# Will this change to a Trainium2 kernel pass its check?

The kernel runs 3 model parts in a row (loftr, wavlm, wan) on the 8 cores of one Trainium2 chip. It is written with Tile and Bass and kept as a source tree under src/, which a build step joins into one file. The check builds it, runs it in the instruction-level simulator with the race detector on, and compares the outputs with a reference. The source before the change passes.

## The change

~~~diff
--- a/src/common/arena.py
+++ b/src/common/arena.py
@@ -32,14 +32,24 @@
     top = max(e for _, e, _ in placed)
     assert top <= SBUF_BYTES, f"the plan needs {top} bytes of a partition"
     return {b.name: s for s, _, b in placed}, top
+class Live(dict):
+    def __init__(self, bufs):
+        super().__init__()
+        self.bufs, self.stage = bufs, "start"
+    def __getitem__(self, name):
+        b = self.bufs.get(name)
+        assert b is None or at(b.first) <= at(self.stage) <= at(b.last), f"{name} in {self.stage}: planned for {b.first} ... {b.last}"
+        return super().__getitem__(name)
 class Arena:
     def __init__(self, tc, pool, psum, bufs):
         self.tc, self.pool, self.banks = tc, pool, psum
         self.bufs = {b.name: b for b in bufs}
         assert len(self.bufs) == len(bufs), "two buffers of one name"
         self.offsets, self.top = place(bufs)
+        self.live = Live(self.bufs)
     def sbuf(self, name, rows=None):
         b = self.bufs[name]
+        assert at(b.first) <= at(self.live.stage) <= at(b.last), f"{name} taken in {self.live.stage}: planned for {b.first} ... {b.last}"
         shape = [rows or b.rows, *b.shape]
         return self.pool.tile(shape, b.dtype, name=name.replace(".", "_"), tag=name, bufs=b.bufs, offset=self.offsets[name])
     def psum(self, shape, dtype=F32, kind="one"):
--- a/src/common/halves.py
+++ b/src/common/halves.py
@@ -2,14 +2,14 @@
 from src.common.types import ALU, BF16
 ROWS = 64
 HALVES = ((0, slice(0, 64)), (1, slice(64, 128)))
-def project(k, ps, lhs, rhs, bias=None):
+def project(k, ps, lhs, rhs, bias=None, stop=True):
     pairs = [([x] * 2, [rhs(i, 0), rhs(i, 1)]) for i, x in enumerate(lhs)]
     if bias:
         pick, row = bias
         pairs.insert(0, ([pick] * 2, [row(0), row(1)]))
     for i, (left, right) in enumerate(pairs):
         for h, p in HALVES:
-            k.nc.tensor.matmul(ps[p, :], left[h], right[h], start=i == 0, stop=i == len(pairs) - 1)
+            k.nc.tensor.matmul(ps[p, :], left[h], right[h], start=i == 0 and bias is not None, stop=stop and i == len(pairs) - 1)
 def stats(k, chunks, eps, name):
     nc = k.nc
     raw = k.small(name + "_raw", [128, len(chunks), nc.vector.BN_STATS_DIM])
--- a/src/common/kernel.py
+++ b/src/common/kernel.py
@@ -11,7 +11,7 @@
         self.arena = Arena(tc, pool, psum, bufs)
         self.scratch = scratch
         self.sbuf, self.psum = self.arena.sbuf, self.arena.psum
-        self.live = {}
+        self.live = self.arena.live
         self.pids = {q: q.partition_id() for q in (self.nc.sync, self.nc.scalar)}
         self.pid = self.pids[self.nc.sync]
         self.exchange = Exchange(self, exchanges)
--- a/src/common/vectors.py
+++ b/src/common/vectors.py
@@ -7,7 +7,7 @@
 SIZES = {name: sum(e[1] for e in entries) for name, entries in BANKS.items()}
 BUFS = [
     Buf("vec.rows_first", (128,), BF16, "start", "start"),
-    Buf("vec.rows_later", (128,), BF16, "start", "loftr.q"),
+    Buf("vec.rows_later", (128,), BF16, "start", "loftr.down"),
     Buf("vec.cols_first", (SIZES["first"],), F32, "start", "loftr.up"),
     Buf("vec.cols_later", (SIZES["later"],), F32, "start", "wan.end"),
 ]
--- a/src/loftr/attention.py
+++ b/src/loftr/attention.py
@@ -1,4 +1,5 @@
 from src.common.types import ACT, ALU
+from src.common.warm import NS
 from src.loftr.config import FLOOR, PAIRS, TILES, TOKENS
 def by_tile(ap):
     lead = " ".join("abcd"[: len(ap.shape) - 1])
@@ -50,6 +51,7 @@
         a.scores(unit)
     for unit in range(3, 2 * TILES):
         a.scores(unit)
+        k.warm.fill(NS)
         a.values(unit - 3)
         if unit == TILES + 2:
             a.divide(0)
--- a/src/schedule.py
+++ b/src/schedule.py
@@ -48,26 +48,26 @@
     "loftr.kv": (qkv.keys_and_values,),
     "loftr.q": (
         opened("loftr.y"), load("loftr.w_mup", "loftr.w_mdown", "wavlm.w_q", "wavlm.w_k", "wavlm.w_v", "wavlm.w_o"),
-        batch("middle", "sync", wavlm_load.gains, wan_load.memory), qkv.queries, turn_vectors, rope.tables, fill(3),
+        batch("middle", "sync", wavlm_load.gains, wan_load.memory), qkv.queries, fill(6),
     ),
     "loftr.attn": (attention.attend,),
     "loftr.out": (mlp.out_projection,),
     "loftr.up": (tables(GELU), mlp.up),
-    "loftr.down": (mlp.down, tables(LOGS), opened("wavlm.mix"), fill(6)),
+    "loftr.down": (mlp.down, tables(LOGS), opened("wavlm.mix"), turn_vectors, rope.tables, fill(3)),
     "wavlm.qkv": (load("wavlm.w_up", "wavlm.w_down", "wan.w_mod", "wan.w_ck"), wavlm_qkv.qkv, wavlm_out.load_residual),
     "wavlm.attn": (wavlm_attention.attend, mlp.output, opened("wavlm.h2"), load("wan.w_cv"), memory.columns, fill(3)),
     "wavlm.out": (wavlm_out.out_projection,),
     "wavlm.gather": (
         wavlm_out.gather_rows, opened("wavlm.parts"), load("wan.w_q", "wan.w_k", "wan.w_v"), wavlm_out.residual_rows,
-        memory.keys, tables(GELU), fill(2),
+        memory.keys, tables(GELU), fill(1),
     ),
     "wavlm.mlp": (wavlm_mlp.mlp, close, opened("wan.x")),
     "wan.mod": (tables(EXPS), mod.modulation, tables(LOGS)),
-    "wan.memory": (memory.values,),
+    "wan.memory": (fill(2),),
     "wavlm.reduce": (wavlm_mlp.reduce,),
     "wavlm.end": (),
     "wan.x": (enter.enter, opened("wan.stats"), load("wan.w_o")),
-    "wan.values": (fill(6),),
+    "wan.values": (memory.values,),
     "wan.qk": (mod.gains, wan_qkv.inputs, wan_qkv.queries_keys, rope.send_stats, enter.residual),
     "wan.v": (
         memory.scale_keys, memory.send, enter.send_output, close, load("wan.w_cq"), opened("wan.mix"),
@@ -77,7 +77,7 @@
     "wan.attn": (wan_attention.attend, wavlm_mlp.output, opened("wan.h2"), load("wan.w_co", "wan.w_up")),
     "wan.gates": (mod.gates, fill(3)),
     "wan.out": (load("wan.w_down"), wan_out.out_projection),
-    "wan.queries": (cross.queries,),
+    "wan.queries": (cross.queries, wan_out.out_residual),
     "wan.cross": (cross.cross,),
     "wan.crossout": (wan_out.cross_out,),
     "wan.gather": (wan_out.gather_rows, opened("wan.parts"), tables(GELU), fill(4)),
@@ -95,6 +95,7 @@
     ):
         k = Kernel(tc, ins, outs, pool, psum, scratch, PLAN, LOADS, EXCHANGES)
         for stage in STAGES:
+            k.live.stage = stage
             with tc.nc.named_scope(stage):
                 for work in WORK[stage]:
                     work(k)
--- a/src/wan/attention.py
+++ b/src/wan/attention.py
@@ -3,10 +3,11 @@
 from src.common.pipeline import pipelined
 from src.common.softmax import Softmax
 from src.common.types import BF16
+from src.common.warm import NS
 class Attention:
     def __init__(self, k):
         self.k, self.mix, self.soft = k, k.sbuf("wan.mix"), Softmax(k, 1, "wan_soft")
-        self.ps, self.p, self.total, self.pT = {}, {}, {}, {}
+        self.ps, self.p, self.total, self.turned, self.pT = {}, {}, {}, {}, {}
     def scores(self, u):
         k, t, (h, i) = self.k, self.k.live, divmod(u, 4)
         self.ps[u] = ps = k.psum([128, 1, 512])
@@ -22,8 +23,12 @@
             k.nc.tensor.transpose(turned[:, key, :], p[:, 0, key * 128 : (key + 1) * 128], k.consts.ident)
         if i == 0:
             self.pT[h] = k.sbuf("wan.pT")
-        copy = k.nc.vector.tensor_copy if u % 2 else k.nc.scalar.copy
-        copy(self.pT[h][:, :, i * 128 : (i + 1) * 128], turned[:])
+        self.turned[u] = turned
+        k.warm.fill(2 * NS)
+    def copy(self, u):
+        h, i = divmod(u, 4)
+        copy = self.k.nc.scalar.copy if u % 3 else self.k.nc.vector.tensor_copy
+        copy(self.pT[h][:, :, i * 128 : (i + 1) * 128], self.turned.pop(u)[:])
     def values(self, u):
         k, (h, i) = self.k, divmod(u, 4)
         if i < 3:
@@ -33,7 +38,7 @@
         k.nc.scalar.copy(self.mix[:, :, h, :], ps[:].rearrange("p (s t) -> p s t", s=8))
 def attend(k):
     a = Attention(k)
-    pipelined(8, (0, a.scores), (1, a.exponents), (2, a.turn), (4, a.values))
+    pipelined(8, (0, a.scores), (1, a.exponents), (3, a.copy), (2, a.turn), (4, a.values))
     received = k.live["wan.mix_all"][:].rearrange("p (r h) t -> p r (h t)", h=2)
     k.exchange.send(0, SWAP_COLUMNS, a.mix[:].rearrange("p s h t -> p s (h t)"), received)
     k.exchange.close()
--- a/src/wan/cross.py
+++ b/src/wan/cross.py
@@ -3,27 +3,30 @@
 from src.common.norm import inverse_root
 from src.common.pipeline import pipelined
 from src.common.softmax import Softmax
-from src.common.types import ACT, ALU, BF16
+from src.common.types import ACT, ALU, AX
+from src.common.warm import NS
 from src.wan.config import D, EPS, SCALE, TILES
-from src.wan.out import column, project, slots
+from src.wan.out import Project, chunk, column, slots
 def queries(k):
     nc, t = k.nc, k.live
     x2T, cq, t["wan.cqT"] = k.sbuf("wan.x2T"), k.sbuf("wan.cq"), k.sbuf("wan.cqT")
-    for c, copy in enumerate((nc.vector.tensor_copy, nc.scalar.copy)):
-        copy(x2T[:, c, :, :], halves.turn(k, t["wan.x2b"][:, 384 * c : 384 * c + 384], 3)[:])
     sums, gain = k.small("wan_cq_sums", [128, 2]), k.small("wan_cq_gain", [128, TILES])
     nc.vector.tensor_tensor(gain[:], k.vectors["wan_g_cqn"], k.vectors["wan_g_ckn"], ALU.mult)
-    def emit(c, ps):
-        junk, at = k.sbuf("wan.junk"), slice(384 * c, 384 * c + 384)
-        nc.vector.tensor_copy(cq[:, at], ps[:])
-        nc.scalar.activation(junk[:], ps[:], ACT.Square, accum_out=sums[:, c : c + 1])
+    project = Project(k, "cq")
+    for step, copy in enumerate((nc.scalar.copy, nc.scalar.copy)):
+        copy(x2T[:, step, :, :], halves.turn(k, t["wan.x2b"][:, chunk(step)], 3)[:])
+        lhs = [(f, column(x2T, slot)) for slot, f in slots() if slot[0] == step]
+        for c in range(2):
+            ps = project.add(c, lhs, first=step == 0, last=step == 1)
+            if step:
+                nc.vector.tensor_copy(cq[:, chunk(c)], ps[:])
+                nc.scalar.activation(k.sbuf("wan.junk")[:], ps[:], ACT.Square, accum_out=sums[:, c : c + 1])
+    for c in range(2):
         out = halves.by_half(t["wan.cqT"][:, c, :, :])
-        nc.vector.tensor_tensor(out, halves.by_half(halves.turn(k, cq[:, at], 3)[:]), halves.spread(gain[:], 6, 3 * c, 3), ALU.mult)
-    project(k, "cq", [(f, column(x2T, slot)) for slot, f in slots()], emit)
+        nc.vector.tensor_tensor(out, halves.by_half(halves.turn(k, cq[:, chunk(c)], 3)[:]), halves.spread(gain[:], 6, 3 * c, 3), ALU.mult)
     scale, ps = k.small("wan_cq_scale", [128, 1]), k.psum([128, 2])
     nc.tensor.matmul(ps[:], k.consts.pair_mean, sums[:], start=True, stop=True)
-    nc.vector.tensor_copy(sums[:], ps[:])
-    nc.vector.tensor_tensor(scale[:], sums[:, 0:1], sums[:, 1:2], ALU.add)
+    nc.vector.reduce_sum(scale[:], ps[:], axis=AX.X)
     inverse_root(k, scale[:], scale[:], EPS, 2.0 / D)
     nc.vector.tensor_scalar_mul(scale[:], scale[:], SCALE)
     t["wan.cscale"] = scale
@@ -31,7 +34,7 @@
     def __init__(self, k):
         self.k, self.soft = k, Softmax(k, 1, "wan_csoft")
         self.keys = k.live["wan.ck_all"][:].rearrange("p r h m -> p (r h) m")
-        self.ps, self.p, self.total, self.pT, self.out = {}, {}, {}, {}, {}
+        self.ps, self.p, self.total, self.turned, self.pT, self.out = {}, {}, {}, {}, {}, {}
     def heads(self, u):
         c, j = divmod(u, 3)
         return [(h, p, 6 * h + 3 * c + j, (c, j, h)) for h, p in halves.HALVES]
@@ -45,8 +48,11 @@
     def turn(self, u):
         k, p = self.k, self.p.pop(u)
         self.soft.divide(p, self.total.pop(u))
-        self.pT[u] = k.sbuf("wan.cpT")
-        k.nc.vector.tensor_copy(self.pT[u][:], halves.turn(k, p[:, 0, :], 2)[:])
+        self.turned[u] = halves.turn(k, p[:, 0, :], 2)
+        k.warm.fill(NS)
+    def copy(self, u):
+        self.pT[u] = self.k.sbuf("wan.cpT")
+        self.k.nc.scalar.copy(self.pT[u][:], self.turned.pop(u)[:])
     def values(self, u):
         k, (c, j), pT = self.k, divmod(u, 3), self.pT.pop(u)
         if j == 0:
@@ -59,5 +65,5 @@
 def cross(k):
     k.live["wan.cmix"] = k.sbuf("wan.cmix")
     a = Cross(k)
-    pipelined(6, (0, a.scores), (1, a.exponents), (2, a.turn), (3, a.values))
+    pipelined(6, (0, a.scores), (1, a.exponents), (2, a.turn), (2, a.copy), (3, a.values))
 
--- a/src/wan/out.py
+++ b/src/wan/out.py
@@ -9,35 +9,47 @@
 def column(tile, slot):
     c, j, h = slot
     return tile[:, c, j, 64 * h : 64 * h + 64]
-def project(k, name, lhs, emit):
-    w, rows, row = k.live["wan.w_" + name], k.live["wan.rows"], ROW_BIASES.index("b_" + name)
-    for c in range(2):
-        at = [slice(HALF * h + 384 * c, HALF * h + 384 * c + 384) for h in range(2)]
-        ps, bias = k.psum([128, 384]), (row_pick(k, N_ROWS, row, TOKENS), lambda h: rows[0:N_ROWS, at[h]])
-        halves.project(k, ps, [x for _, x in lhs], lambda i, h: w[:, lhs[i][0], at[h]], bias)
-        emit(c, ps)
+class Project:
+    def __init__(self, k, name):
+        self.k, self.w, self.row = k, k.live["wan.w_" + name], ROW_BIASES.index("b_" + name)
+        self.ps = [k.psum([128, 384]), k.psum([128, 384])]
+    def add(self, c, lhs, first=True, last=True):
+        k, at = self.k, [slice(HALF * h + 384 * c, HALF * h + 384 * c + 384) for h in range(2)]
+        rows = k.live["wan.rows"]
+        bias = (row_pick(k, N_ROWS, self.row, TOKENS), lambda h: rows[0:N_ROWS, at[h]]) if first else None
+        halves.project(k, self.ps[c], [x for _, x in lhs], lambda i, h: self.w[:, lhs[i][0], at[h]], bias, stop=last)
+        return self.ps[c]
+def chunk(c):
+    return slice(384 * c, 384 * c + 384)
 def out_projection(k):
     nc, t = k.nc, k.live
     t["wan.x2"], t["wan.x2b"] = x2, x2b = k.sbuf("wan.x2"), k.sbuf("wan.x2b")
-    def emit(c, ps):
-        at = slice(384 * c, 384 * c + 384)
+    project, lhs = Project(k, "o"), [(f, t["wan.mix_all"][:, f, :]) for f in range(TILES)]
+    for c in range(2):
+        at, ps = chunk(c), project.add(c, lhs)
         nc.vector.tensor_tensor(x2[:, at], ps[:], t["wan.gate2"][:, at], ALU.mult)
-        nc.vector.tensor_tensor(x2[:, at], x2[:, at], t["wan.res"][:, at], ALU.add)
-        nc.scalar.copy(x2b[:, at], x2[:, at])
-    project(k, "o", [(f, t["wan.mix_all"][:, f, :]) for f in range(TILES)], emit)
+        nc.vector.tensor_tensor(x2b[:, at], x2[:, at], t["wan.res"][:, at], ALU.add)
+def out_residual(k):
+    for c in range(2):
+        x2 = k.live["wan.x2"][:, chunk(c)]
+        k.nc.vector.tensor_tensor(x2, x2, k.live["wan.res"][:, chunk(c)], ALU.add)
 def cross_out(k):
     nc, t = k.nc, k.live
     t["wan.x3"], t["wan.x3n"] = x3, x3n = k.sbuf("wan.x3"), k.sbuf("wan.x3n")
-    at = [slice(0, 384), slice(384, 768)]
-    lhs = [(f, column(t["wan.cmix"], slot)) for slot, f in slots()]
-    project(k, "co", lhs, lambda c, ps: nc.vector.tensor_tensor(x3[:, at[c]], ps[:], t["wan.x2"][:, at[c]], ALU.add))
-    mean, rstd = halves.stats(k, [x3[:, a] for a in at], EPS, "wan_ln2")
-    for a in at:
-        normalize(k, x3n[:, a], x3[:, a], mean, rstd)
+    project = Project(k, "co")
+    for step in range(2):
+        lhs = [(f, column(t["wan.cmix"], slot)) for slot, f in slots() if slot[0] == step]
+        for c in range(2):
+            ps = project.add(c, lhs, first=step == 0, last=step == 1)
+            if step:
+                nc.vector.tensor_tensor(x3[:, chunk(c)], ps[:], t["wan.x2"][:, chunk(c)], ALU.add)
+    mean, rstd = halves.stats(k, [x3[:, chunk(c)] for c in range(2)], EPS, "wan_ln2")
+    for c in range(2):
+        normalize(k, x3n[:, chunk(c)], x3[:, chunk(c)], mean, rstd)
 def gather_rows(k):
     nc, t, h2 = k.nc, k.live, k.sbuf("wan.h2")
     for c in range(2):
-        ps, tmp = halves.turn(k, t["wan.x3n"][:, 384 * c : 384 * c + 384], 3), k.sbuf("wan.h2t")
+        ps, tmp = halves.turn(k, t["wan.x3n"][:, chunk(c)], 3), k.sbuf("wan.h2t")
         out = halves.by_half(h2[:, c, :].rearrange("p (j c) -> p j c", j=3))
         gain, bias = t["wan.gain4"][:], t["wan.mod"][:, 36:48]
         nc.vector.tensor_tensor(tmp[:], halves.by_half(ps[:]), halves.spread(gain, 6, 3 * c, 3), ALU.mult)
--- a/src/wan/plan.py
+++ b/src/wan/plan.py
@@ -4,10 +4,10 @@
 WEIGHTS = [
     Buf("wan.w_mod", (TILES, 1152), BF16, "loftr.attn", "wan.mod"),
     Buf("wan.w_ck", (TILES, 256), BF16, "loftr.down", "wavlm.gather"),
-    Buf("wan.w_cv", (TILES, 256), BF16, "loftr.down", "wan.memory"),
+    Buf("wan.w_cv", (TILES, 256), BF16, "loftr.down", "wan.values"),
     Buf("wan.w_q", (TILES, 256), BF16, "wavlm.qkv", "wan.qk"),
     Buf("wan.w_k", (TILES, 256), BF16, "wavlm.qkv", "wan.qk"),
-    Buf("wan.w_v", (TILES, 256), BF16, "wavlm.qkv", "wan.v"),
+    Buf("wan.w_v", (TILES, 256), BF16, "wavlm.qkv", "wan.rope"),
     Buf("wan.w_o", (TILES, D), BF16, "wavlm.mlp", "wan.out"),
     Buf("wan.w_cq", (TILES, D), BF16, "wan.qk", "wan.queries"),
     Buf("wan.w_co", (TILES, D), BF16, "wan.attn", "wan.crossout"),
@@ -16,9 +16,9 @@
 ]
 EARLY = [
     Buf("wan.rows", (D,), BF16, "start", "wan.reduce"),
-    Buf("wan.cos_in", (4, 64), BF16, "start", "loftr.q"),
-    Buf("wan.sin_in", (4, 64), BF16, "start", "loftr.q"),
-    Buf("wan.twice", (4, 64, 2), BF16, "start", "loftr.q", bufs=2),
+    Buf("wan.cos_in", (4, 64), BF16, "start", "loftr.down"),
+    Buf("wan.sin_in", (4, 64), BF16, "start", "loftr.down"),
+    Buf("wan.twice", (4, 64, 2), BF16, "start", "loftr.down", bufs=2),
     Buf("wan.cosT", (512,), BF16, "loftr.q", "wan.rope"),
     Buf("wan.sinT", (512,), BF16, "loftr.q", "wan.rope"),
     Buf("wan.mem", (2, D), BF16, "loftr.q", "wavlm.attn"),
@@ -34,22 +34,22 @@
     Buf("wan.cstat", (MEMORY,), F32, "wavlm.gather", "wan.x"),
     Buf("wan.cstat_all", (MEMORY,), F32, "wavlm.mlp", "wan.v"),
     Buf("wan.crk", (MEMORY,), F32, "wan.v", "wan.v"),
-    Buf("wan.ck_all", (8, 2, MEMORY), BF16, "wan.qk", "wan.cross"),
-    Buf("wan.cv_all", (8, 2, 256), BF16, "wan.qk", "wan.cross"),
+    Buf("wan.ck_all", (8, 2, MEMORY), BF16, "wan.x", "wan.cross"),
+    Buf("wan.cv_all", (8, 2, 256), BF16, "wan.x", "wan.cross"),
 ]
 SELF = [
     Buf("wan.xn", (384,), BF16, "wan.x", "wan.x"),
     Buf("wan.x", (3, 128), BF16, "wan.x", "wan.x"),
     Buf("wan.xT", (8, 6 * TOKENS), BF16, "wavlm.mlp", "wan.qk"),
-    Buf("wan.hT", (TILES, 512), BF16, "wan.qk", "wan.v"),
+    Buf("wan.hT", (TILES, 512), BF16, "wan.qk", "wan.rope"),
     Buf("wan.sq", (2, 512), BF16, "wan.qk", "wan.qk", bufs=2),
     Buf("wan.qg", (2, 512), BF16, "wan.qk", "wan.v"),
     Buf("wan.kg", (2, 512), BF16, "wan.qk", "wan.v"),
     Buf("wan.v", (4, 256), BF16, "wan.v", "wan.attn"),
     Buf("wan.stat_q", (4,), F32, "wan.qk", "wan.v"),
     Buf("wan.stat_k", (512,), F32, "wan.qk", "wan.v"),
-    Buf("wan.stat_q_all", (8, 4), F32, "wan.qk", "wan.rope"),
-    Buf("wan.stat_k_all", (512,), F32, "wan.qk", "wan.rope"),
+    Buf("wan.stat_q_all", (8, 4), F32, "wan.x", "wan.rope"),
+    Buf("wan.stat_k_all", (512,), F32, "wan.x", "wan.rope"),
     Buf("wan.rk", (512,), F32, "wan.rope", "wan.rope"),
     Buf("wan.rq", (4,), F32, "wan.rope", "wan.attn"),
     Buf("wan.t1", (512,), BF16, "wan.v", "wan.v", bufs=2),
@@ -59,10 +59,10 @@
     Buf("wan.p", (1, 512), BF16, "wan.attn", "wan.attn", bufs=3),
     Buf("wan.pT", (4, 512), BF16, "wan.attn", "wan.attn", bufs=2),
     Buf("wan.mix", (8, 2, TOKENS), BF16, "wan.attn", "wan.out"),
-    Buf("wan.mix_all", (16, TOKENS), BF16, "wan.attn", "wan.out"),
+    Buf("wan.mix_all", (16, TOKENS), BF16, "wan.v", "wan.out"),
 ]
 CROSS = [
-    Buf("wan.res", (HALF,), BF16, "wan.v", "wan.out"),
+    Buf("wan.res", (HALF,), BF16, "wan.qk", "wan.queries"),
     Buf("wan.x2", (HALF,), F32, "wan.out", "wan.crossout"),
     Buf("wan.x2b", (HALF,), BF16, "wan.out", "wan.queries"),
     Buf("wan.x2T", (2, 3, 128), BF16, "wan.queries", "wan.queries"),
@@ -76,12 +76,12 @@
     Buf("wan.x3n", (HALF,), BF16, "wan.crossout", "wan.gather"),
     Buf("wan.h2t", (3, 2, TOKENS), BF16, "wan.gather", "wan.gather", bufs=2),
     Buf("wan.h2", (2, 6 * TOKENS), BF16, "wan.gather", "wan.up"),
-    Buf("wan.h2a", (8, 6 * TOKENS), BF16, "wan.out", "wan.up"),
-    Buf("wan.h2b", (8, 6 * TOKENS), BF16, "wan.out", "wan.up"),
+    Buf("wan.h2a", (8, 6 * TOKENS), BF16, "wan.attn", "wan.up"),
+    Buf("wan.h2b", (8, 6 * TOKENS), BF16, "wan.attn", "wan.up"),
     Buf("wan.hid", (HTILES, 512), BF16, "wan.up", "wan.down"),
     Buf("wan.part", (4, D), BF16, "wan.down", "wan.reduce"),
-    Buf("wan.parts_a", (2, D), BF16, "wan.up", "wan.reduce"),
-    Buf("wan.parts_b", (2, D), BF16, "wan.up", "wan.reduce"),
+    Buf("wan.parts_a", (2, D), BF16, "wan.gather", "wan.reduce"),
+    Buf("wan.parts_b", (2, D), BF16, "wan.gather", "wan.reduce"),
     Buf("wan.last", (384,), F32, "wan.reduce", "wan.reduce", bufs=2),
     Buf("wan.y", (2, 384), BF16, "wan.reduce", "wan.end"),
     Buf("wan.y_all", (4, D), BF16, "wan.down", "wan.end"),
--- a/src/wavlm/attention.py
+++ b/src/wavlm/attention.py
@@ -2,10 +2,11 @@
 from src.common.pipeline import pipelined
 from src.common.softmax import Softmax
 from src.common.types import BF16
+from src.common.warm import NS
 class Attention:
     def __init__(self, k):
         self.k, self.mix, self.soft = k, k.sbuf("wavlm.mix"), Softmax(k, 2, "wavlm_soft")
-        self.ps, self.p, self.total, self.pT = {}, {}, {}, {}
+        self.ps, self.p, self.total, self.turned, self.pT = {}, {}, {}, {}, {}
     def scores(self, u):
         k, t, (b, i) = self.k, self.k.live, divmod(u, 2)
         self.ps[u] = ps = k.psum([128, 2, 2, 128])
@@ -25,7 +26,11 @@
                 k.nc.tensor.transpose(turned[:, key, head, :], p[:, head, key * 128 : (key + 1) * 128], k.consts.ident)
         if i == 0:
             self.pT[b] = k.sbuf("wavlm.pT")
-        k.nc.scalar.copy(self.pT[b][:, :, :, i, :], turned[:])
+        self.turned[u] = turned
+        k.warm.fill(NS)
+    def copy(self, u):
+        b, i = divmod(u, 2)
+        self.k.nc.scalar.copy(self.pT[b][:, :, :, i, :], self.turned.pop(u)[:])
     def values(self, u):
         k, (b, i) = self.k, divmod(u, 2)
         if i == 0:
@@ -38,7 +43,7 @@
             k.nc.vector.tensor_copy(out, ps[p, head, :].rearrange("p (i m) -> p i m", i=2))
 def attend(k):
     a = Attention(k)
-    pipelined(4, (0, a.scores), (1, a.exponents), (2, a.turn), (3, a.values))
+    pipelined(4, (0, a.scores), (1, a.exponents), (2, a.turn), (2, a.copy), (3, a.values))
     k.exchange.send(0, SWAP_COLUMNS, a.mix[:])
     k.exchange.close()
 
--- a/src/wavlm/plan.py
+++ b/src/wavlm/plan.py
@@ -31,7 +31,7 @@
     Buf("wavlm.part", (4, D), BF16, "wavlm.mlp", "wavlm.reduce"),
     Buf("wavlm.parts", (4, D), BF16, "wavlm.gather", "wavlm.reduce"),
     Buf("wavlm.z2", (HALF,), F32, "wavlm.reduce", "wavlm.end"),
-    Buf("wavlm.y", (HALF,), BF16, "wavlm.end", "wan.v"),
+    Buf("wavlm.y", (HALF,), BF16, "wavlm.reduce", "wan.v"),
     Buf("wavlm.y_all", (4, D), BF16, "wan.x", "wan.attn"),
 ]
 EXCHANGES = {
~~~

## Review

The diff moves turn_vectors from stage loftr.q to the end of loftr.down and stretches vec.rows_later. The question: which vectors are in each bank of src/common/vectors.py, and what does turn fill?

~~~text
$ cat -n src/common/vectors.py | sed -n '1,60p'
1	from src.common.arena import Buf
2	from src.common.types import BF16, F32
3	from src.loftr.config import COLUMN_VECTORS as LOFTR
4	from src.wan.config import COLUMN_VECTORS as WAN
5	from src.wavlm.config import COLUMN_VECTORS as WAVLM
6	BANKS = {"first": LOFTR, "later": WAVLM + WAN}
7	SIZES = {name: sum(e[1] for e in entries) for name, entries in BANKS.items()}
8	BUFS = [
9	    Buf("vec.rows_first", (128,), BF16, "start", "start"),
10	    Buf("vec.rows_later", (128,), BF16, "start", "loftr.q"),
11	    Buf("vec.cols_first", (SIZES["first"],), F32, "start", "loftr.up"),
12	    Buf("vec.cols_later", (SIZES["later"],), F32, "start", "wan.end"),
13	]
14	class Vectors:
15	    def __init__(self, k):
16	        self.k, self.at, self.banks = k, {}, {}
17	    def add(self, bank, batch):
18	        k = self.k
19	        self.banks[bank] = rows, cols = k.sbuf("vec.rows_" + bank), k.sbuf("vec.cols_" + bank)
20	        k.nc.vector.memset(rows[:], 0.0)
21	        at = 0
22	        for name, n, width, own in BANKS[bank]:
23	            src = k.ins[name]
24	            if len(src.shape) == 2:
25	                src = src.rearrange("o c -> (o c)")
26	            src = src.rearrange("(r p) -> r p", p=width)
27	            if own:
28	                src = src[own(k.pids[batch.queue], n), :]
29	            batch.add(rows, rows[at : at + n, 0:width], src)
30	            self.at[name] = (cols, at, n)
31	            at += n
32	    def turn(self, bank):
33	        nc, (rows, cols) = self.k.nc, self.banks.pop(bank)
34	        ps = self.k.psum([128, 128], BF16)
35	        nc.tensor.transpose(ps[:], rows[:], self.k.consts.ident)
36	        nc.vector.tensor_copy(cols[:], ps[:, 0 : SIZES[bank]])
37	    def __getitem__(self, name):
38	        cols, at, n = self.at[name]
39	        return cols[:, at : at + n]
~~~

Bank "first" holds the LOFTR vectors, bank "later" WAVLM and WAN; turn writes the columns, a reader of a later vector before it would meet unwritten bytes. The question: what does the whole schedule run between loftr.q and the new place of turn_vectors?

~~~text
$ cat -n src/schedule.py | sed -n '1,80p'
1	from concourse import mybir
2	from src.common import consts, vectors, warm
3	from src.common.kernel import Kernel
4	from src.common.stages import STAGES
5	from src.loftr import attention, load as loftr_load, mlp, plan as loftr_plan, qkv
6	from src.wan import attention as wan_attention, cross, enter, load as wan_load, memory, mlp as wan_mlp, mod
7	from src.wan import out as wan_out, plan as wan_plan, qkv as wan_qkv, rope
8	from src.wavlm import attention as wavlm_attention, load as wavlm_load, mlp as wavlm_mlp, out as wavlm_out
9	from src.wavlm import plan as wavlm_plan, qkv as wavlm_qkv
10	PLAN = [*consts.BUFS, *warm.BUFS, *vectors.BUFS, *loftr_plan.BUFS, *wavlm_plan.BUFS, *wan_plan.BUFS]
11	LOADS = [*loftr_load.LOADS, *wavlm_load.LOADS, *wan_load.LOADS]
12	EXCHANGES = {**loftr_plan.EXCHANGES, **wavlm_plan.EXCHANGES, **wan_plan.EXCHANGES}
13	ORDERED = {getattr(mybir.EngineType, e) for e in ("SP", "PE", "DVE", "Activation")}
14	def load(*names):
15	    return lambda k: k.stream.issue(*names)
16	def opened(name):
17	    return lambda k: k.exchange.open(name)
18	def fill(us):
19	    return lambda k: k.warm.fill(int(us * 1000))
20	def tables(set_name):
21	    return lambda k: k.nc.scalar.preload_act_table_set(set_name)
22	LOGS, EXPS, GELU = "natural_log_exp_and_others", "exp_and_others", "gelu_apprx_tanh_and_others"
23	def batch(name, queue, *adders):
24	    def issue(k):
25	        b = k.batch(getattr(k.nc, queue), name)
26	        for add in adders:
27	            add(k, b)
28	        b.issue()
29	    return issue
30	def close(k):
31	    k.exchange.close()
32	def ident(k, b):
33	    k.consts.add_first(b)
34	def other_tables(k, b):
35	    k.consts.add_later(b)
36	def vectors_of(bank):
37	    return lambda k, b: k.vectors.add(bank, b)
38	def turn_vectors(k):
39	    k.vectors.turn("later")
40	WORK = {
41	    "start": (
42	        batch("rows", "sync", loftr_load.rows), batch("first", "scalar", ident, vectors_of("first"), loftr_load.small), tables(LOGS),
43	        load("loftr.w_k", "loftr.w_v", "loftr.w_q", "loftr.w_o"),
44	        batch("later", "sync", other_tables, wavlm_load.small, wavlm_load.positions, vectors_of("later"), wan_load.small),
45	        opened("loftr.kv"), fill(8),
46	    ),
47	    "loftr.norm": (qkv.norm,),
48	    "loftr.kv": (qkv.keys_and_values,),
49	    "loftr.q": (
50	        opened("loftr.y"), load("loftr.w_mup", "loftr.w_mdown", "wavlm.w_q", "wavlm.w_k", "wavlm.w_v", "wavlm.w_o"),
51	        batch("middle", "sync", wavlm_load.gains, wan_load.memory), qkv.queries, turn_vectors, rope.tables, fill(3),
52	    ),
53	    "loftr.attn": (attention.attend,),
54	    "loftr.out": (mlp.out_projection,),
55	    "loftr.up": (tables(GELU), mlp.up),
56	    "loftr.down": (mlp.down, tables(LOGS), opened("wavlm.mix"), fill(6)),
57	    "wavlm.qkv": (load("wavlm.w_up", "wavlm.w_down", "wan.w_mod", "wan.w_ck"), wavlm_qkv.qkv, wavlm_out.load_residual),
58	    "wavlm.attn": (wavlm_attention.attend, mlp.output, opened("wavlm.h2"), load("wan.w_cv"), memory.columns, fill(3)),
59	    "wavlm.out": (wavlm_out.out_projection,),
60	    "wavlm.gather": (
61	        wavlm_out.gather_rows, opened("wavlm.parts"), load("wan.w_q", "wan.w_k", "wan.w_v"), wavlm_out.residual_rows,
62	        memory.keys, tables(GELU), fill(2),
63	    ),
64	    "wavlm.mlp": (wavlm_mlp.mlp, close, opened("wan.x")),
65	    "wan.mod": (tables(EXPS), mod.modulation, tables(LOGS)),
66	    "wan.memory": (memory.values,),
67	    "wavlm.reduce": (wavlm_mlp.reduce,),
68	    "wavlm.end": (),
69	    "wan.x": (enter.enter, opened("wan.stats"), load("wan.w_o")),
70	    "wan.values": (fill(6),),
71	    "wan.qk": (mod.gains, wan_qkv.inputs, wan_qkv.queries_keys, rope.send_stats, enter.residual),
72	    "wan.v": (
73	        memory.scale_keys, memory.send, enter.send_output, close, load("wan.w_cq"), opened("wan.mix"),
74	        lambda k: rope.turn(k, "k"), lambda k: rope.turn(k, "q"), lambda k: wan_qkv.values(k, (0, 1)),
75	    ),
76	    "wan.rope": (rope.apply_rms, lambda k: wan_qkv.values(k, (2, 3))),
77	    "wan.attn": (wan_attention.attend, wavlm_mlp.output, opened("wan.h2"), load("wan.w_co", "wan.w_up")),
78	    "wan.gates": (mod.gates, fill(3)),
79	    "wan.out": (load("wan.w_down"), wan_out.out_projection),
80	    "wan.queries": (cross.queries,),
~~~

The diff stretches vec.rows_later, wan.cos_in, wan.sin_in and wan.twice through loftr.down, so other buffers may have to move. The question: what are the planned bytes and lifetimes of every Buf in src/loftr and what are the vector readers there?

~~~text
$ grep -rnE 'Buf\(|vectors\[|COLUMN_VECTORS|live\["|sbuf\(' src/loftr
src/loftr/config.py:9:COLUMN_VECTORS = (
src/loftr/mlp.py:15:    t["loftr.x2"], t["loftr.x2n"] = x2, x2n = k.sbuf("loftr.x2"), k.sbuf("loftr.x2n")
src/loftr/mlp.py:22:    h2T, t["loftr.hid"] = k.sbuf("loftr.h2T"), k.sbuf("loftr.hid")
src/loftr/mlp.py:23:    gain, bias = k.vectors["loftr_g_m"], k.vectors["loftr_b_m"]
src/loftr/mlp.py:25:    w, bias = t["loftr.w_mup"], k.vectors["loftr_b_mup"]
src/loftr/mlp.py:31:        z = k.sbuf("loftr.zh")
src/loftr/mlp.py:37:    t["loftr.y"], yT = y, _ = k.sbuf("loftr.y"), k.sbuf("loftr.yT")
src/loftr/mlp.py:49:    k.nc.sync.dma_start(out=k.outs[0].rearrange("(t p) c -> p t c", p=128), in_=k.live["loftr.y_all"][:])
src/loftr/plan.py:5:    Buf("loftr.w_q", (6, D), BF16, "start", "loftr.q"),
src/loftr/plan.py:6:    Buf("loftr.w_k", (6, D), BF16, "start", "loftr.kv"),
src/loftr/plan.py:7:    Buf("loftr.w_v", (6, D), BF16, "start", "loftr.kv"),
src/loftr/plan.py:8:    Buf("loftr.w_o", (6, D), BF16, "start", "loftr.out"),
src/loftr/plan.py:9:    Buf("loftr.w_mup", (6, HIDDEN), BF16, "start", "loftr.up"),
src/loftr/plan.py:10:    Buf("loftr.w_mdown", (12, D), BF16, "start", "loftr.down"),
src/loftr/plan.py:11:    Buf("loftr.rows", (D,), BF16, "start", "loftr.down"),
src/loftr/plan.py:12:    Buf("loftr.causal", (16,), BF16, "start", "loftr.attn"),
src/loftr/plan.py:13:    Buf("loftr.x", (D,), BF16, "start", "loftr.out", rows=TOKENS),
src/loftr/plan.py:14:    Buf("loftr.xn", (D,), BF16, "loftr.norm", "loftr.norm", rows=TOKENS),
src/loftr/plan.py:15:    Buf("loftr.hT", (6, TOKENS), BF16, "loftr.norm", "loftr.q"),
src/loftr/plan.py:16:    Buf("loftr.z", (6, TOKENS), F32, "loftr.kv", "loftr.q", bufs=2),
src/loftr/plan.py:17:    Buf("loftr.e", (6, TOKENS), F32, "loftr.kv", "loftr.q", bufs=2),
src/loftr/plan.py:18:    Buf("loftr.qp", (PAIRS, 2, TOKENS), BF16, "start", "loftr.attn"),
src/loftr/plan.py:19:    Buf("loftr.kT", (PAIRS * TOKENS,), BF16, "loftr.kv", "loftr.q"),
src/loftr/plan.py:20:    Buf("loftr.v", (D,), BF16, "loftr.kv", "loftr.q", rows=TOKENS),
src/loftr/plan.py:21:    Buf("loftr.kT_in", (8, PAIRS * TOKENS), BF16, "start", "loftr.attn"),
src/loftr/plan.py:22:    Buf("loftr.v_all", (TILES, D), BF16, "start", "loftr.attn"),
src/loftr/plan.py:23:    Buf("loftr.s", (TILES, 2, 3, 2, TOKENS), BF16, "loftr.attn", "loftr.attn"),
src/loftr/plan.py:24:    Buf("loftr.root", (3, 2, TOKENS), F32, "loftr.attn", "loftr.attn", bufs=2),
src/loftr/plan.py:25:    Buf("loftr.mixT", (PAIRS, TOKENS), BF16, "loftr.attn", "loftr.out"),
src/loftr/plan.py:26:    Buf("loftr.x2", (D,), F32, "loftr.out", "loftr.down", rows=TOKENS),
src/loftr/plan.py:27:    Buf("loftr.x2n", (D,), BF16, "loftr.out", "loftr.up", rows=TOKENS),
src/loftr/plan.py:28:    Buf("loftr.h2T", (6, TOKENS), BF16, "loftr.up", "loftr.up"),
src/loftr/plan.py:29:    Buf("loftr.zh", (6, TOKENS), F32, "loftr.up", "loftr.up", bufs=2),
src/loftr/plan.py:30:    Buf("loftr.hid", (12, TOKENS), BF16, "loftr.up", "loftr.down"),
src/loftr/plan.py:31:    Buf("loftr.y", (D,), BF16, "loftr.down", "wavlm.attn", rows=TOKENS),
src/loftr/plan.py:32:    Buf("loftr.yT", (6, 64), BF16, "loftr.down", "wavlm.qkv"),
src/loftr/plan.py:33:    Buf("loftr.y_all", (TILES, D), BF16, "loftr.q", "wavlm.attn"),
src/loftr/attention.py:10:        self.k, self.s, self.sums = k, k.sbuf("loftr.s"), {}
src/loftr/attention.py:11:        self.keys = k.live["loftr.kT_in"][:].rearrange("p r i -> p (r i)")
src/loftr/attention.py:14:        nc, mask, qp = k.nc, k.live["loftr.causal"], k.live["loftr.qp"]
(54 lines in all)
~~~

The schedule runs attend, out_projection, up and down of LOFTR before the new place, and the grep showed three COLUMN_VECTORS of LOFTR, read by mlp.py, and loftr.s living in loftr.attn only. Which rule places buffers, and what byte limit does it assert?

~~~text
$ cat -n src/common/arena.py | sed -n '1,75p'
1	from dataclasses import dataclass
2	from src.common.stages import at
3	from src.common.types import BF16, F32, PART
4	SBUF_BYTES = 208_000
5	BANK = 2048
6	@dataclass(frozen=True)
7	class Buf:
8	    name: str
9	    shape: tuple
10	    dtype: object
11	    first: str
12	    last: str
13	    bufs: int = 1
14	    rows: int = PART
15	    @property
16	    def bytes(self):
17	        n = 4 if self.dtype == F32 else 2
18	        for d in self.shape:
19	            n *= d
20	        return -(-n // 32) * 32
21	    def meets(self, other):
22	        return at(self.first) <= at(other.last) and at(other.first) <= at(self.last)
23	def place(bufs):
24	    placed = []
25	    for b in sorted(bufs, key=lambda b: (-b.bytes * b.bufs, b.name)):
26	        size, low = b.bytes * b.bufs, 0
27	        for start, end, _ in sorted((s, e, o.name) for s, e, o in placed if b.meets(o)):
28	            if start - low >= size:
29	                break
30	            low = max(low, end)
31	        placed.append((low, low + size, b))
32	    top = max(e for _, e, _ in placed)
33	    assert top <= SBUF_BYTES, f"the plan needs {top} bytes of a partition"
34	    return {b.name: s for s, _, b in placed}, top
35	class Arena:
36	    def __init__(self, tc, pool, psum, bufs):
37	        self.tc, self.pool, self.banks = tc, pool, psum
38	        self.bufs = {b.name: b for b in bufs}
39	        assert len(self.bufs) == len(bufs), "two buffers of one name"
40	        self.offsets, self.top = place(bufs)
41	    def sbuf(self, name, rows=None):
42	        b = self.bufs[name]
43	        shape = [rows or b.rows, *b.shape]
44	        return self.pool.tile(shape, b.dtype, name=name.replace(".", "_"), tag=name, bufs=b.bufs, offset=self.offsets[name])
45	    def psum(self, shape, dtype=F32, kind="one"):
46	        return self.banks.tile(shape, dtype, name="ps_" + kind, tag=kind, **KINDS[kind])
47	KINDS = {"one": dict(offset=0, bufs=7), "warm": dict(offset=7 * BANK, bufs=1)}
~~~

Placement is first fit by size over stages, capped at 208000 bytes, with no check of a tile held outside live. Which stages bound the constants and warm tiles, who calls halves.project, and where are NS and AX defined?

~~~text
$ grep -rnE '^NS\b|^AX\b|\bAX =|^[A-Z]+, .*=|Buf\("(const|warm|ident)|halves\.project\(|^ *(D|TILES|TOKENS|PAIRS|HIDDEN|HALF|MEMORY|HTILES)\b.* = |^ +Buf\(.*(consts?|warm)|[^_]twice|import .*AX|STAGES =' src
src/wan/config.py:2:D, HALF = 1536, 768
src/wan/config.py:3:TILES = 12
src/wan/config.py:5:TOKENS = 64
src/wan/config.py:6:MEMORY = 256
src/wan/config.py:7:HIDDEN, HTILE, HTILES = 560, 112, 5
src/wan/mlp.py:38:        halves.project(k, ps, [k.consts.fold_block(b) for b in range(4)], lambda b, h: parts[b][:, at[h]], bias)
src/wan/rope.py:3:from src.common.types import ALU, AX, BF16
src/wan/rope.py:8:        twice, out = k.sbuf("wan.twice"), k.sbuf(f"wan.{name}T")
src/wan/rope.py:9:        nc.vector.tensor_copy(twice[:], t[f"wan.{name}_in"][:].unsqueeze(3).to_broadcast([128, 4, 64, 2]))
src/wan/rope.py:12:            nc.tensor.transpose(ps[:, i, :], twice[:, i, :, :].rearrange("p c d -> p (c d)"), k.consts.ident)
src/wan/plan.py:21:    Buf("wan.twice", (4, 64, 2), BF16, "start", "loftr.q", bufs=2),
src/wan/out.py:17:        halves.project(k, ps, [x for _, x in lhs], lambda i, h: w[:, lhs[i][0], at[h]], bias)
src/wavlm/config.py:2:D, HALF = 768, 384
src/wavlm/config.py:4:TOKENS = 64
src/wavlm/config.py:5:HIDDEN = 384
src/wavlm/mlp.py:30:    halves.project(k, ps, [k.consts.fold_block(b) for b in range(4)], lambda b, h: parts[:, b, HALF * h : HALF * (h + 1)], bias)
src/wavlm/out.py:17:    halves.project(k, ps, [mix[:, i, :] for i in range(6)], lambda i, h: w[:, i, HALF * h : HALF * (h + 1)], bias)
src/schedule.py:22:LOGS, EXPS, GELU = "natural_log_exp_and_others", "exp_and_others", "gelu_apprx_tanh_and_others"
src/common/stages.py:1:STAGES = (
src/common/warm.py:3:BUFS = [Buf("warm", (512,), BF16, "start", "wan.end")]
src/common/warm.py:4:NS = 213
src/common/consts.py:8:    Buf("consts", (sum(COLUMNS.values()),), BF16, "start", "wan.end"),
src/common/consts.py:9:    Buf("ident", (128,), BF16, "start", "wan.end"),
src/common/consts.py:10:    Buf("const_values", (8,), F32, "start", "wan.end"),
src/common/types.py:6:AX = mybir.AxisListType
src/common/softmax.py:1:from src.common.types import ACT, AX
src/loftr/config.py:1:D = 768
src/loftr/config.py:2:HEADS, HEAD = 12, 64
src/loftr/config.py:3:PAIRS = 6
src/loftr/config.py:4:TILES = 5
src/loftr/config.py:5:TOKENS = 80
src/loftr/config.py:6:HIDDEN = 1536
~~~

The grep showed consts, ident and warm living to wan.end, NS and AX defined, all other halves.project callers passing bias. The extended buffers may still collide or overflow. Which buffers and stages does the WAN plan hold?

~~~text
$ cat -n src/wan/plan.py | sed -n '1,80p'
1	from src.common.arena import Buf
2	from src.common.types import BF16, F32
3	from src.wan.config import D, HALF, HIDDEN, HTILES, MEMORY, TILES, TOKENS
4	WEIGHTS = [
5	    Buf("wan.w_mod", (TILES, 1152), BF16, "loftr.attn", "wan.mod"),
6	    Buf("wan.w_ck", (TILES, 256), BF16, "loftr.down", "wavlm.gather"),
7	    Buf("wan.w_cv", (TILES, 256), BF16, "loftr.down", "wan.memory"),
8	    Buf("wan.w_q", (TILES, 256), BF16, "wavlm.qkv", "wan.qk"),
9	    Buf("wan.w_k", (TILES, 256), BF16, "wavlm.qkv", "wan.qk"),
10	    Buf("wan.w_v", (TILES, 256), BF16, "wavlm.qkv", "wan.v"),
11	    Buf("wan.w_o", (TILES, D), BF16, "wavlm.mlp", "wan.out"),
12	    Buf("wan.w_cq", (TILES, D), BF16, "wan.qk", "wan.queries"),
13	    Buf("wan.w_co", (TILES, D), BF16, "wan.attn", "wan.crossout"),
14	    Buf("wan.w_up", (TILES, HIDDEN), BF16, "wan.attn", "wan.up"),
15	    Buf("wan.w_down", (HTILES, D), BF16, "wan.out", "wan.down"),
16	]
17	EARLY = [
18	    Buf("wan.rows", (D,), BF16, "start", "wan.reduce"),
19	    Buf("wan.cos_in", (4, 64), BF16, "start", "loftr.q"),
20	    Buf("wan.sin_in", (4, 64), BF16, "start", "loftr.q"),
21	    Buf("wan.twice", (4, 64, 2), BF16, "start", "loftr.q", bufs=2),
22	    Buf("wan.cosT", (512,), BF16, "loftr.q", "wan.rope"),
23	    Buf("wan.sinT", (512,), BF16, "loftr.q", "wan.rope"),
24	    Buf("wan.mem", (2, D), BF16, "loftr.q", "wavlm.attn"),
25	    Buf("wan.memT", (TILES, MEMORY), BF16, "wavlm.attn", "wan.values"),
26	    Buf("wan.silu", (TILES,), BF16, "wan.mod", "wan.mod"),
27	    Buf("wan.mod_own", (9,), F32, "wan.mod", "wan.x"),
28	    Buf("wan.mod", (72,), F32, "wavlm.mlp", "wan.reduce"),
29	    Buf("wan.gate2", (HALF,), F32, "wan.gates", "wan.out"),
30	    Buf("wan.gate5", (HALF,), F32, "wan.gates", "wan.reduce"),
31	    Buf("wan.ck", (2, MEMORY), BF16, "wavlm.gather", "wan.rope"),
32	    Buf("wan.cv", (2, 256), BF16, "wan.memory", "wan.rope"),
33	    Buf("wan.csq", (2, MEMORY), BF16, "wavlm.gather", "wan.memory"),
34	    Buf("wan.cstat", (MEMORY,), F32, "wavlm.gather", "wan.x"),
35	    Buf("wan.cstat_all", (MEMORY,), F32, "wavlm.mlp", "wan.v"),
36	    Buf("wan.crk", (MEMORY,), F32, "wan.v", "wan.v"),
37	    Buf("wan.ck_all", (8, 2, MEMORY), BF16, "wan.qk", "wan.cross"),
38	    Buf("wan.cv_all", (8, 2, 256), BF16, "wan.qk", "wan.cross"),
39	]
40	SELF = [
41	    Buf("wan.xn", (384,), BF16, "wan.x", "wan.x"),
42	    Buf("wan.x", (3, 128), BF16, "wan.x", "wan.x"),
43	    Buf("wan.xT", (8, 6 * TOKENS), BF16, "wavlm.mlp", "wan.qk"),
44	    Buf("wan.hT", (TILES, 512), BF16, "wan.qk", "wan.v"),
45	    Buf("wan.sq", (2, 512), BF16, "wan.qk", "wan.qk", bufs=2),
46	    Buf("wan.qg", (2, 512), BF16, "wan.qk", "wan.v"),
47	    Buf("wan.kg", (2, 512), BF16, "wan.qk", "wan.v"),
48	    Buf("wan.v", (4, 256), BF16, "wan.v", "wan.attn"),
49	    Buf("wan.stat_q", (4,), F32, "wan.qk", "wan.v"),
50	    Buf("wan.stat_k", (512,), F32, "wan.qk", "wan.v"),
51	    Buf("wan.stat_q_all", (8, 4), F32, "wan.qk", "wan.rope"),
52	    Buf("wan.stat_k_all", (512,), F32, "wan.qk", "wan.rope"),
53	    Buf("wan.rk", (512,), F32, "wan.rope", "wan.rope"),
54	    Buf("wan.rq", (4,), F32, "wan.rope", "wan.attn"),
55	    Buf("wan.t1", (512,), BF16, "wan.v", "wan.v", bufs=2),
56	    Buf("wan.t2", (512,), BF16, "wan.v", "wan.v", bufs=2),
57	    Buf("wan.qT", (2, 512), BF16, "wan.v", "wan.attn"),
58	    Buf("wan.kT", (2, 512), BF16, "wan.v", "wan.attn"),
59	    Buf("wan.p", (1, 512), BF16, "wan.attn", "wan.attn", bufs=3),
60	    Buf("wan.pT", (4, 512), BF16, "wan.attn", "wan.attn", bufs=2),
61	    Buf("wan.mix", (8, 2, TOKENS), BF16, "wan.attn", "wan.out"),
62	    Buf("wan.mix_all", (16, TOKENS), BF16, "wan.attn", "wan.out"),
63	]
64	CROSS = [
65	    Buf("wan.res", (HALF,), BF16, "wan.v", "wan.out"),
66	    Buf("wan.x2", (HALF,), F32, "wan.out", "wan.crossout"),
67	    Buf("wan.x2b", (HALF,), BF16, "wan.out", "wan.queries"),
68	    Buf("wan.x2T", (2, 3, 128), BF16, "wan.queries", "wan.queries"),
69	    Buf("wan.cq", (HALF,), BF16, "wan.queries", "wan.queries"),
70	    Buf("wan.junk", (384,), F32, "wan.queries", "wan.queries", bufs=2),
71	    Buf("wan.cqT", (2, 3, 128), BF16, "wan.queries", "wan.cross"),
72	    Buf("wan.cp", (1, MEMORY), BF16, "wan.cross", "wan.cross", bufs=3),
73	    Buf("wan.cpT", (2, 128), BF16, "wan.cross", "wan.cross", bufs=2),
74	    Buf("wan.cmix", (2, 3, 128), BF16, "wan.cross", "wan.crossout"),
75	    Buf("wan.x3", (HALF,), F32, "wan.crossout", "wan.reduce"),
76	    Buf("wan.x3n", (HALF,), BF16, "wan.crossout", "wan.gather"),
77	    Buf("wan.h2t", (3, 2, TOKENS), BF16, "wan.gather", "wan.gather", bufs=2),
78	    Buf("wan.h2", (2, 6 * TOKENS), BF16, "wan.gather", "wan.up"),
79	    Buf("wan.h2a", (8, 6 * TOKENS), BF16, "wan.out", "wan.up"),
80	    Buf("wan.h2b", (8, 6 * TOKENS), BF16, "wan.out", "wan.up"),
~~~

The WAN plan is to be read beside the WavLM plan, since both share the partition with the LOFTR buffers listed before. Which WavLM weights and buffers are planned over loftr.attn, loftr.up and loftr.down?

~~~text
$ cat -n src/wavlm/plan.py | sed -n '1,50p'
1	from src.common.arena import Buf
2	from src.common.types import BF16, F32
3	from src.wavlm.config import D, HALF, HIDDEN, TOKENS
4	BUFS = [
5	    Buf("wavlm.w_q", (6, 128), BF16, "start", "wavlm.qkv"),
6	    Buf("wavlm.w_k", (6, 128), BF16, "start", "wavlm.qkv"),
7	    Buf("wavlm.w_v", (6, 128), BF16, "start", "wavlm.qkv"),
8	    Buf("wavlm.w_o", (6, D), BF16, "loftr.q", "wavlm.out"),
9	    Buf("wavlm.w_up", (6, HIDDEN), BF16, "loftr.attn", "wavlm.mlp"),
10	    Buf("wavlm.w_down", (3, D), BF16, "loftr.attn", "wavlm.mlp"),
11	    Buf("wavlm.rows", (D,), BF16, "start", "wavlm.reduce"),
12	    Buf("wavlm.gains", (4, HALF), BF16, "loftr.q", "wavlm.end"),
13	    Buf("wavlm.pos", (2, 2, 256), BF16, "start", "wavlm.attn"),
14	    Buf("wavlm.x", (HALF,), BF16, "wavlm.qkv", "wavlm.out"),
15	    Buf("wavlm.hT", (8, 6 * TOKENS), BF16, "loftr.q", "wavlm.qkv"),
16	    Buf("wavlm.hTv", (6, 512), BF16, "wavlm.qkv", "wavlm.qkv"),
17	    Buf("wavlm.qT", (512,), BF16, "wavlm.qkv", "wavlm.attn"),
18	    Buf("wavlm.kp", (2, 512), BF16, "start", "wavlm.attn"),
19	    Buf("wavlm.v", (4, 128), BF16, "wavlm.qkv", "wavlm.attn"),
20	    Buf("wavlm.p", (2, 256), BF16, "wavlm.attn", "wavlm.attn", bufs=2),
21	    Buf("wavlm.pT", (2, 2, 2, 128), BF16, "wavlm.attn", "wavlm.attn", bufs=2),
22	    Buf("wavlm.mix", (8, TOKENS), BF16, "wavlm.attn", "wavlm.out"),
23	    Buf("wavlm.mix_all", (8, TOKENS), BF16, "loftr.down", "wavlm.out"),
24	    Buf("wavlm.z", (HALF,), F32, "wavlm.out", "wavlm.gather"),
25	    Buf("wavlm.xn", (HALF,), BF16, "wavlm.out", "wavlm.gather"),
26	    Buf("wavlm.x1", (HALF,), F32, "wavlm.gather", "wavlm.reduce"),
27	    Buf("wavlm.t", (3, 2, TOKENS), BF16, "wavlm.gather", "wavlm.gather"),
28	    Buf("wavlm.h2", (3, 2, TOKENS), BF16, "wavlm.gather", "wavlm.mlp"),
29	    Buf("wavlm.h2T", (8, 6 * TOKENS), BF16, "wavlm.attn", "wavlm.mlp"),
30	    Buf("wavlm.hid", (3, 512), BF16, "wavlm.mlp", "wavlm.mlp"),
31	    Buf("wavlm.part", (4, D), BF16, "wavlm.mlp", "wavlm.reduce"),
32	    Buf("wavlm.parts", (4, D), BF16, "wavlm.gather", "wavlm.reduce"),
33	    Buf("wavlm.z2", (HALF,), F32, "wavlm.reduce", "wavlm.end"),
34	    Buf("wavlm.y", (HALF,), BF16, "wavlm.end", "wan.v"),
35	    Buf("wavlm.y_all", (4, D), BF16, "wan.x", "wan.attn"),
36	]
37	EXCHANGES = {
38	    "wavlm.mix": ("wavlm.mix_all",),
39	    "wavlm.h2": ("wavlm.h2T",),
40	    "wavlm.parts": ("wavlm.parts",),
41	}
~~~

By the plans the stretched inputs newly share stages with LOFTR attention and MLP tiles, and also with wan.w_mod, wavlm.w_up and wavlm.w_down from loftr.attn on and with wan.w_ck and wavlm.mix_all in loftr.down; place keeps buffers whose stages meet apart. Still open: does any stage before the new turn read a WAVLM or WAN vector?

~~~text
$ grep -rnE 'vectors\[|vectors\.|\.live\.(get|pop|items|setdefault)|in k\.live' src
src/wan/cross.py:15:    nc.vector.tensor_tensor(gain[:], k.vectors["wan_g_cqn"], k.vectors["wan_g_ckn"], ALU.mult)
src/wan/mlp.py:10:    w, bias = t["wan.w_up"], k.vectors["wan_b_up"]
src/wan/mod.py:6:    cond, w = k.vectors["wan_cond"], t["wan.w_mod"]
src/wan/mod.py:16:    nc.vector.tensor_tensor(own[:], ps[:], k.vectors["wan_b_mod"], ALU.add)
src/wan/memory.py:24:        nc.scalar.activation(ck[:, h, :], ps[:], ACT.Identity, bias=k.vectors["wan_b_ck"][:, h : h + 1])
src/wan/qkv.py:24:        bias, gains = k.vectors["wan_b_" + name], k.vectors[f"wan_g_{name}n"]
src/wavlm/mlp.py:11:    up, down, h2T, bias = t["wavlm.w_up"], t["wavlm.w_down"], by_feature(t["wavlm.h2T"], 6), k.vectors["wavlm_b_up"]
src/wavlm/qkv.py:14:        nc.scalar.activation(kp[p, head, :], ps[p, :], ACT.Identity, bias=k.vectors["wavlm_b_k"][p, :])
src/wavlm/qkv.py:17:    nc.vector.tensor_scalar(qT[:], ps[:], k.vectors["wavlm_b_q"], SCALE, op0=ALU.add, op1=ALU.mult)
src/wavlm/out.py:25:    nc.vector.tensor_tensor(tmp[:], halves.by_half(ps[:]), halves.spread(k.vectors["wavlm_g_a"], 3), ALU.mult)
src/wavlm/out.py:26:    nc.vector.tensor_tensor(h2[:], tmp[:], halves.spread(k.vectors["wavlm_b_a"], 3), ALU.add)
src/schedule.py:10:PLAN = [*consts.BUFS, *warm.BUFS, *vectors.BUFS, *loftr_plan.BUFS, *wavlm_plan.BUFS, *wan_plan.BUFS]
src/schedule.py:37:    return lambda k, b: k.vectors.add(bank, b)
src/schedule.py:39:    k.vectors.turn("later")
src/loftr/mlp.py:23:    gain, bias = k.vectors["loftr_g_m"], k.vectors["loftr_b_m"]
src/loftr/mlp.py:25:    w, bias = t["loftr.w_mup"], k.vectors["loftr_b_mup"]
src/loftr/qkv.py:12:    k.vectors.turn("first")
src/loftr/qkv.py:13:    gain, bias = k.vectors["loftr_g_a"], k.vectors["loftr_b_a"]
src/loftr/qkv.py:37:    elu_plus_one(k, ps, k.vectors["loftr_b_k"], [(kT[:].rearrange("p (k t) -> p k t", k=6), slice(0, 128))], by_token=True)
src/loftr/qkv.py:49:    elu_plus_one(k, ps, k.vectors["loftr_b_q"], [(qp[low, :, 0, :], low), (qp[high, :, 1, :], high)])
~~~

From the diff's move of memory.values: which tiles does it read in stage wan.values, and does csq, planned to wan.memory, stay out of it?

~~~text
$ cat -n src/wan/memory.py | sed -n '1,60p'
1	from src.common.exchange import SLOTS
2	from src.common.linear import accumulate, row_bias
3	from src.common.norm import inverse_root
4	from src.common.types import ACT, ALU, BF16
5	from src.wan.config import D, EPS, MEMORY, N_ROWS, TILES
6	def columns(k):
7	    nc, t = k.nc, k.live
8	    mem, t["wan.memT"] = t["wan.mem"], k.sbuf("wan.memT")
9	    for i in range(0, TILES, 2):
10	        ps = k.psum([128, 2, 2, 128], BF16)
11	        for n in range(2):
12	            for tile in range(2):
13	                nc.tensor.transpose(ps[:, n, tile, :], mem[:, tile, (i + n) * 128 : (i + n + 1) * 128], k.consts.ident)
14	        copy = nc.scalar.copy if i % 4 else nc.vector.tensor_copy
15	        copy(t["wan.memT"][:, i : i + 2, :], ps[:].rearrange("p n t c -> p n (t c)"))
16	def keys(k):
17	    nc, t = k.nc, k.live
18	    memT, t["wan.ck"] = t["wan.memT"], k.sbuf("wan.ck")
19	    ck = t["wan.ck"]
20	    sq, t["wan.cstat"] = k.sbuf("wan.csq"), k.sbuf("wan.cstat")
21	    for h in range(2):
22	        ps = k.psum([128, MEMORY])
23	        accumulate(nc, ps[:], [(t["wan.w_ck"][:, i, h * 128 : (h + 1) * 128], memT[:, i, :]) for i in range(TILES)])
24	        nc.scalar.activation(ck[:, h, :], ps[:], ACT.Identity, bias=k.vectors["wan_b_ck"][:, h : h + 1])
25	        nc.vector.tensor_tensor(sq[:, h, :], ck[:, h, :], ck[:, h, :], ALU.mult)
26	    ps = k.psum([1, MEMORY])
27	    accumulate(nc, ps[:], [(k.consts.ones[:, 0:1], sq[:, h, :]) for h in range(2)])
28	    nc.vector.tensor_copy(t["wan.cstat"][0:1, :], ps[:])
29	def values(k):
30	    nc, t = k.nc, k.live
31	    memT, t["wan.cv"] = t["wan.memT"], k.sbuf("wan.cv")
32	    bias = row_bias(k, t["wan.rows"], N_ROWS, 5, 0, 256, 128)
33	    for tile in range(2):
34	        ps = k.psum([128, 256])
35	        accumulate(nc, ps[:], [bias] + [(memT[:, i, tile * 128 : (tile + 1) * 128], t["wan.w_cv"][:, i, :]) for i in range(TILES)])
36	        nc.scalar.copy(t["wan.cv"][:, tile, :], ps[:])
37	def scale_keys(k):
38	    nc, t = k.nc, k.live
39	    ck, rk, ps = t["wan.ck"], k.sbuf("wan.crk"), k.psum([128, MEMORY])
40	    nc.tensor.matmul(ps[:], k.consts.ones32[0:6, :], t["wan.cstat_all"][0:6, :], start=True, stop=True)
41	    inverse_root(k, rk[:], ps[:], EPS, 1.0 / D)
42	    nc.vector.tensor_tensor(ck[:], ck[:], rk[:].unsqueeze(1).to_broadcast([128, 2, MEMORY]), ALU.mult)
43	def send(k):
44	    for n, name in ((2, "ck"), (3, "cv")):
45	        dst, src = k.live[f"wan.{name}_all"], k.live["wan." + name]
46	        k.exchange.send(n, SLOTS, src[:].rearrange("p a c -> p (a c)"), dst[:].rearrange("p r a c -> p r (a c)"))
~~~

The grep listed the vector readers: src/loftr names loftr_ vectors, the others lie in src/wavlm and src/wan; memory.values reads memT, rows and w_cv, not csq. Open: which tiles do the stage-checked accesses and the exchanges in src/wan name?

~~~text
$ grep -rnE '^def |^EXCHANGES|^    "wan\.|t\[f?"wan\.(mod|mod_own|y|y_all|parts|cos|sin|stat|hT|res|xT|rk|h2a|\{)|live\["wavlm|k\.sbuf\("wan\.(y|part|res)' src/wan
src/wan/cross.py:9:def queries(k):
src/wan/cross.py:59:def cross(k):
src/wan/mlp.py:7:def up(k):
src/wan/mlp.py:19:def down(k):
src/wan/mlp.py:21:    hid, part, w = t["wan.hid"], k.sbuf("wan.part"), t["wan.w_down"]
src/wan/mlp.py:30:def reduce(k):
src/wan/mlp.py:32:    y, rows, row = k.sbuf("wan.y"), t["wan.rows"], ROW_BIASES.index("b_down")
src/wan/mlp.py:33:    parts = [t["wan.parts_a"][:, 0, :], t["wan.parts_a"][:, 1, :], t["wan.parts_b"][:, 0, :], t["wan.parts_b"][:, 1, :]]
src/wan/mlp.py:42:            k.exchange.send(0, ROWS, y[p, c, :], t["wan.y_all"][:, :, at[h]], sizes=dict(t=4, j=16))
src/wan/mlp.py:44:def output(k):
src/wan/rope.py:5:def tables(k):
src/wan/rope.py:9:        nc.vector.tensor_copy(twice[:], t[f"wan.{name}_in"][:].unsqueeze(3).to_broadcast([128, 4, 64, 2]))
src/wan/rope.py:14:        t[f"wan.{name}T"] = out
src/wan/rope.py:15:def send_stats(k):
src/wan/rope.py:17:    k.exchange.send(0, SLOTS, t["wan.stat_q"][:])
src/wan/rope.py:18:    k.exchange.send(1, dict(repeat="R p c -> S (R p) c"), t["wan.stat_k"][0:1, :], t["wan.stat_k_all"][0:8, :])
src/wan/rope.py:19:def turn(k, name):
src/wan/rope.py:21:    src, cos, sin = t[f"wan.{name}g"], t["wan.cosT"], t["wan.sinT"]
src/wan/rope.py:22:    t[f"wan.{name}T"] = out = k.sbuf(f"wan.{name}T")
src/wan/rope.py:29:def apply_rms(k):
src/wan/rope.py:33:    nc.tensor.matmul(ps[:], k.consts.ones32[0:6, :], t["wan.stat_k_all"][0:6, :], start=True, stop=True)
src/wan/rope.py:35:    nc.vector.reduce_sum(rq[:], t["wan.stat_q_all"][:, 0:6, :].rearrange("p r c -> p c r"), axis=AX.X)
src/wan/plan.py:90:EXCHANGES = {
src/wan/plan.py:91:    "wan.x": ("wan.xT", "wan.mod", "wan.cstat_all"),
src/wan/plan.py:92:    "wan.stats": ("wan.stat_q_all", "wan.stat_k_all", "wan.ck_all", "wan.cv_all", "wavlm.y_all"),
src/wan/plan.py:93:    "wan.mix": ("wan.mix_all",),
src/wan/plan.py:94:    "wan.h2": ("wan.h2a", "wan.h2b"),
src/wan/plan.py:95:    "wan.parts": ("wan.parts_a", "wan.parts_b"),
src/wan/plan.py:96:    "wan.y": ("wan.y_all",),
src/wan/mod.py:4:def modulation(k):
src/wan/mod.py:15:    t["wan.mod_own"] = own = k.sbuf("wan.mod_own")
src/wan/mod.py:17:def gains(k):
src/wan/mod.py:21:def gates(k):
src/wan/enter.py:5:def enter(k):
src/wan/enter.py:12:    k.exchange.send(1, SLOTS, t["wan.mod_own"][:], t["wan.mod"][:].rearrange("p (r m) -> p r m", r=8))
src/wan/enter.py:16:def send_output(k):
src/wan/enter.py:20:def residual(k):
src/wan/enter.py:21:    k.live["wan.res"] = res = k.sbuf("wan.res")
src/wan/enter.py:24:            k.nc.sync.dma_start(out=res[to, 384 * h : 384 * h + 384], in_=k.live["wavlm.y"][p, :])
src/wan/memory.py:6:def columns(k):
(66 lines in all)
~~~

The stretched receive tiles depend on when an exchange takes them: what does open allocate, and which semaphores order send and receive?

~~~text
$ cat -n src/common/exchange.py | sed -n '1,80p'
1	from src.common.types import CORES
2	GROUP = [list(range(CORES))]
3	class Exchange:
4	    def __init__(self, k, buffers):
5	        self.k, self.buffers = k, buffers
6	        self.arrived = {}
7	        self.open_name = None
8	    def open(self, name):
9	        k = self.k
10	        for b in self.buffers[name]:
11	            k.live[b] = k.sbuf(b)
12	        outs = [k.live[b][:] for b in self.buffers[name]]
13	        self.open_name, self.block = name, k.tc.collective(replica_groups=GROUP, shared_outs=outs, sems=len(outs))
14	        self.cc, self.turn = self.block.__enter__(), 0
15	        self.incs = [0] * len(outs)
16	    def send(self, buf, form, src, dst=None, **more):
17	        name = self.buffers[self.open_name][buf]
18	        dst = self.k.live[name][:] if dst is None else dst
19	        self.incs[buf] += self.cc.remote_dma_broadcast_einops(dst, src, remote_sem=self.cc.sems[buf], **form, **more)
20	    def close(self):
21	        for sem, inc, name in zip(self.cc.sems, self.incs, self.buffers[self.open_name]):
22	            wait = self.cc.wait_inc(sem, inc, acquire=[self.k.live[name][:]])
23	            self.arrived.setdefault(self.open_name, wait)
24	        self.block.__exit__(None, None, None)
25	        self.open_name = None
26	SLOTS = dict(repeat="R p c -> S p R c")
27	ROWS = dict(repeat="R (j t) c -> S (R j) t c")
28	SWAP_COLUMNS = dict(rearrange="R p S c -> S p R c")
29	SWAP_ROWS = dict(rearrange="R (S j) t c -> S (R j) t c")
~~~

From the exchange code, open allocates each receive tile and enters a collective on it; close waits per buffer, and the stretched starts match the opening stages. The WAN list was cut at 40 lines. Do the accesses in src/wavlm/out.py stay inside their planned stages?

~~~text
$ grep -rnE '^def |wavlm\.[a-zA-Z0-9_]+"' src/wavlm/out.py
7:def load_residual(k):
8:    k.live["wavlm.x"] = x = k.sbuf("wavlm.x")
12:def out_projection(k):
14:    t["wavlm.z"], t["wavlm.xn"] = z, xn = k.sbuf("wavlm.z"), k.sbuf("wavlm.xn")
15:    mix, w, rows, ps = t["wavlm.mix_all"], t["wavlm.w_o"], t["wavlm.rows"], k.psum([128, HALF])
18:    nc.vector.tensor_tensor(z[:], ps[:], t["wavlm.x"][:], ALU.add)
19:    t["wavlm.stats"] = mean, rstd = halves.stats(k, [z[:]], EPS, "wavlm_ln")
21:def gather_rows(k):
23:    tmp, h2 = k.sbuf("wavlm.t"), k.sbuf("wavlm.h2")
24:    ps = halves.turn(k, t["wavlm.xn"], 3)
29:def residual_rows(k):
31:    t["wavlm.x1"], gains = k.sbuf("wavlm.x1"), t["wavlm.gains"]
32:    x1 = t["wavlm.x1"]
33:    normalize(k, x1[:], t["wavlm.z"][:], *t["wavlm.stats"])
~~~

The lines of src/wavlm/out.py keep their tiles inside the planned stages; other WavLM files and src/loftr were not checked so. Open stay the warm-up code, Tile's order of reused offsets and the size of consts. The question: does the changed kernel pass the check?

## Verdict

1. turn_vectors and rope.tables move from loftr.q to loftr.down. A later-bank reader before the turn would read unwritten columns. The grep of vectors[ shows only loftr_ names in src/loftr; wavlm_ and wan_ names lie in src/wavlm and src/wan, scheduled from wavlm.qkv on. Closed.
2. Without the stretch, loftr.s (src/loftr/plan.py:23) and other attention tiles could be placed on the bytes of the row inputs. The diff stretches vec.rows_later, cos_in, sin_in and twice to loftr.down, and place in arena.py:23-31 separates buffers whose stages meet. Closed.
3. Space: the four stretches add 256 + 512 + 512 + 2048 = 3328 bytes to loftr.attn. The cap is 208000 bytes; the planned load there and at wan.attn likely fits. The size of consts was not read, so this is open but light.
4. Receive tiles are allocated in exchange.open (exchange.py:10-11). Starts now equal the opening stages: wan.stats in wan.x, wan.mix in wan.v, wan.h2 in wan.attn.
5. memory.values in wan.values reads memT (to wan.values), w_cv (stretched) and rows; memory.send follows in wan.v. Closed.
6. Project omits start only when add gets no bias on step 1; the other halves.project calls pass bias. wan.res lasts to wan.queries for out_residual, before cross_out reads x2. Closed.
7. Pending PSUM copies follow within one step of seven rotating banks, so a deadlock is unlikely. Remaining stage asserts and Tile internals are open but light. The kernel likely passes.

Forecast: passes.

## The check

~~~text
tile_stack_loftr_wavlm_wan.py: 44 modules, 1581 lines
Relative error of output 0 in the simulator: 3.023e-03
Relative error of output 1 in the simulator: 8.205e-03
Relative error of output 2 in the simulator: 7.841e-03
1 passed
~~~

## What the pass rests on

The run passed. The candidate is the stretched last stage of vec.rows_later in src/common/vectors.py, since turn reads that tile from self.banks, past the stage assert. How does Tile decide when a placed tile's bytes are released to another tile on the same offset?

~~~text
$ grep -rnE 'offset|def release|waiting for tile slot|overlap' lib/concourse/tile.py
(library or docs, not printed)
~~~

The grep pointed to lib/concourse/tile.py lines 78, 596, 2147 and 2149, and did not show how slots at an offset are released. Which lines in docs speak of tile slots, pool offsets and implicit releases?

~~~text
$ grep -rnE 'tile slot|offset=|offset:.*None|implicit.*release|release.*(last|slot|tile)|overlapping tile' docs
(library or docs, not printed)
~~~

The grep pointed to docs/trainium-docs/programming-models/02-tile.md lines 48 to 65, where tiles with offsets may overlap and Tile adds waits. The question: what becomes of a tile that is still read after an overlapping tile is written?

~~~text
$ cat -n docs/trainium-docs/programming-models/02-tile.md | sed -n '46,68p'
(library or docs, not printed)
~~~

The page answers: a placed tile's first write waits for the last use of tiles written earlier on its bytes. With the range ending at loftr.q, loftr.e and loftr.z, 3840 bytes each, fill 64512 to 72192, so vec.rows_later likely fits before 74112, under loftr.s. Does removing the stretch stop the build?

The last stage of vec.rows_later, loftr.down, keeps its bytes away from loftr.s until turn has read them. turn takes the tile from self.banks, so the stage assert never sees that read. With the range back at loftr.q, place can put the 256 bytes under loftr.s. The first write there in loftr.attn then waits for the last use of vec.rows_later, the transpose in loftr.down, which stands behind the attention's own work on the tensor engine. Each waits for the other, and Tile's scheduler should report a deadlock at the build.

~~~diff
--- a/src/common/vectors.py
+++ b/src/common/vectors.py
@@ -7,7 +7,7 @@
 SIZES = {name: sum(e[1] for e in entries) for name, entries in BANKS.items()}
 BUFS = [
     Buf("vec.rows_first", (128,), BF16, "start", "start"),
-    Buf("vec.rows_later", (128,), BF16, "start", "loftr.down"),
+    Buf("vec.rows_later", (128,), BF16, "start", "loftr.q"),
     Buf("vec.cols_first", (SIZES["first"],), F32, "start", "loftr.up"),
     Buf("vec.cols_later", (SIZES["later"],), F32, "start", "wan.end"),
 ]
~~~

Likely a deadlock, found by Tile's scheduler at the build: a write of loftr.s in loftr.attn should wait for the release of vec.rows_later, whose transpose comes later on the tensor engine. The simulator should not start.

~~~text
tile_stack_loftr_wavlm_wan.py: 44 modules, 1581 lines
E   concourse.bass_interp.DeadlockException: Deadlock detected!
E   Tile loftr_s_482 (needed by I-487, InstTensorTensor from src/loftr/attention.py:22) is waiting for a slot of tag 'loftr.s' of pool 'arena' (bufs=1); live tiles on the bytes of that tag's free slots: vec_rows_later_178.
E   If tiles on the same bytes must be live at the same time, give one of them other bytes, for example with offset= or a larger ring window.
Core 0 deadlocked waiting for tile slot loftr_s_482 (space=SB, bytes=1228800, tag=Some("loftr.s_arena_95")) in I-487
(cores stuck: [0]; every core's waits and its program are in check.log)
1 failed
~~~

## Why

The change moves turn_vectors from loftr.q to loftr.down and stretches vec.rows_later to loftr.down. place in src/common/arena.py keeps buffers whose stages meet apart, so that tile shares no bytes with loftr.s, planned for loftr.attn; this version passed. By 02-tile.md, where tiles placed with offset= overlap, Tile holds the first write of one back until the last use of the tiles written before on its bytes. With only the last stage set back to loftr.q, the build deadlocked: loftr_s_482, needed at src/loftr/attention.py:22, waited while vec_rows_later_178 was live on its bytes; its transpose comes only in loftr.down. The runs do not isolate the other parts of the change. In these versions the build held where the planned range of vec.rows_later reached the stage of turn_vectors, and deadlocked where it ended before.

Read before the verdict: src/common/vectors.py:1-60, src/schedule.py:1-80, src/common/arena.py:1-75, src/wan/plan.py:1-80, src/wavlm/plan.py:1-50, src/wan/memory.py:1-60, src/common/exchange.py:1-80.
